# Will this change to a Trainium2 kernel pass its check?

The kernel runs 3 model parts in a row (opt350, modernb, gemma1b) on the 8 cores of one Trainium2 chip. It is written with Tile and Bass and kept as a source tree under src/, which a build step joins into one file. The check builds it, runs it in the instruction-level simulator with the race detector on, and compares the outputs with a reference. The source before the change passes.

## The change

~~~diff
--- a/src/common/consts.py
+++ b/src/common/consts.py
@@ -57,10 +57,12 @@
     return cx.vcols[:, first:first + n]
 def load_vectors(cx, lane, vectors):
     sem = cx.vec_sem[lane is cx.act]
-    for name, first, n in vectors:
+    def start(name, first, n):
         src = cx.ins[name]
         flat = src[:, :].flatten() if len(src.shape) == 2 else src[:]
         lane.eng.dma_start(out=cx.vrows[first:first + n, :], in_=flat.rearrange("(r f) -> r f", f=128)).then_inc(sem, 16)
+    for vector in vectors:
+        cx.stream.small.append(lambda v=vector: start(*v)) if lane is cx.sp else start(*vector)
     return (sem, 16 * len(vectors))
 def turn_vectors(cx, loaded, duo, first, end):
     pe, dve = cx.pe, cx.dve
--- a/src/common/stream.py
+++ b/src/common/stream.py
@@ -18,7 +18,7 @@
     def __init__(self, tc, lane):
         self.nc, self.lane = tc.nc, lane
         self.rings = {who: Ring(tc, f"stream_{who}", n) for who, n in ((ALL, RING), (ZERO, RING // 2), (OTHERS, RING // 2))}
-        self.flying = []
+        self.flying, self.small = [], []
         self.limit, self.size = START
     def pieces(self, dst, src):
         if dst.shape[0] > 16 and dst.shape[0] % 16:
@@ -49,7 +49,11 @@
         marks = [self.rings[ALL].next() for _ in pieces]
         for piece, pair in zip(pieces, marks):
             self.start(piece, pair, self.flying)
+            self.start_small(2)
         return [mark for mark, _ in marks]
+    def start_small(self, n=None):
+        for _ in range(len(self.small) if n is None else min(n, len(self.small))):
+            self.small.pop(0)()
     def load_by_rank(self, dst, src):
         marks = [self.rings[ALL].next() for _ in self.pieces(dst, src(0))]
         lane, before = self.lane, (self.lane.n, dict(self.lane.seen))
@@ -77,7 +81,8 @@
             for (dst, src, after), marks in zip(loads, plan[me]):
                 lane.see(*after)
                 for mark in after[1:]:
-                    lane.eng.wait_ge(*mark)
+                    if mark == after[0]:
+                        lane.eng.wait_ge(*mark)
                 for piece, pair in zip(self.pieces(dst, of(src, rank)), marks):
                     self.start(piece, pair, flying)
             left += [x for x in flying if x not in left]
--- a/src/gemma1b/layer.py
+++ b/src/gemma1b/layer.py
@@ -14,7 +14,6 @@
 Exp = mybir.ActivationFunctionType.Exp
 Gelu = mybir.ActivationFunctionType.Gelu_apprx_tanh
 def begin(cx, g):
-    plan.load_gain(cx, g)
     g.shared = shares(cx, g)
 def keys(cx, g, s, after):
     g.staged[s] = cx.stream.load(*plan.cache(cx, "k", s, g.kst[s][:]), after=after)
@@ -28,7 +27,6 @@
     g.pending = cache.start_turn(cx, g, cx.act, cx.act)
 def turn_between(cx, g):
     cache.finish_turn(cx, g, g.pending)
-WITH_MODERNB = 2
 AHEAD = 3
 LATE = 14
 def split(cx, g, zero, others):
@@ -37,17 +35,15 @@
         g.w[name] = g.w.get(name, []) + m
 def key_weights(cx, g, m, t, sent):
     modernb_plan.load(cx, m, 3, [sent])
-    values(cx, g, 1, [t.wo_free])
-    split(cx, g, [("wv", (*plan.rows(cx, "w_v", g.wv), [t.up_free]))],
-          [("wgate", x) for x in plan.share(cx, g, "wgate", [t.down_free], 0, WITH_MODERNB)])
 def clear(cx, g, t):
     cache.clear_values(cx, g, [t.wo_free])
 def turn_rest(cx, g):
     cache.turn_keys(cx, g, cx.dve, cx.act)
 def attention_weights(cx, g, m, t, sent):
     modernb_plan.load(cx, m, 4, [sent])
-    split(cx, g, [(f"w{x}", (*plan.rows(cx, f"w_{x}", getattr(g, f"w{x}")), [t.down_free])) for x in "kq"],
-          [("wgate", x) for x in plan.share(cx, g, "wgate", [], WITH_MODERNB)])
+    split(cx, g, [(f"w{x}", (*plan.rows(cx, f"w_{x}", getattr(g, f"w{x}")), [t.up_free, t.down_free])) for x in "vqk"],
+          [("wgate", x) for x in plan.share(cx, g, "wgate", [t.down_free])])
+    values(cx, g, 1, [t.wo_free])
     values(cx, g, 0, g.keys_turned)
 def last_weights(cx, g, m, mark):
     wo, src = plan.rows(cx, "w_o", g.wo[:])
--- a/src/gemma1b/plan.py
+++ b/src/gemma1b/plan.py
@@ -86,9 +86,10 @@
 def projections(cx, t, names):
     return {n: rows(cx, f"w_{n[1:]}", getattr(t, n)[:]) for n in names}
 def load_gain(cx, t):
-    for q in range(4):
+    def start(q):
         src = cx.ins["gemma1b_g_m2"][q * OUT4:(q + 1) * OUT4].unsqueeze(0).to_broadcast([32, OUT4])
         cx.sp.eng.dma_start(out=t.gain4[32 * q:32 * q + 32, :], in_=src).then_inc(cx.gain_sem, 16)
+    cx.stream.small += [lambda q=q: start(q) for q in range(4)]
     t.gain_in = (cx.gain_sem, 64)
 def share(cx, t, name, after, lo=0, hi=9, zero=False):
     tile, src = getattr(t, name), cx.ins[f"gemma1b_w_{name[1:]}"]
--- a/src/modernb/bands.py
+++ b/src/modernb/bands.py
@@ -3,9 +3,10 @@
 from src.modernb.config import HALF, KT, OWN, REACH, WIN
 ALU = mybir.AluOpType
 def load_turns(cx, t):
-    for i, name in enumerate(("modernb_cos", "modernb_sin")):
+    def start(i, name):
         src = cx.ins[name][:, :].rearrange("(p k) i -> p (k i)", k=3)
         cx.sp.eng.dma_start(out=t.turnrows[:, i, :], in_=src).then_inc(cx.turn_sem, 16)
+    cx.stream.small += [lambda: start(0, "modernb_cos"), lambda: start(1, "modernb_sin")]
     return (cx.turn_sem, 32)
 def build(cx, t, edge):
     pool = cx.pool
--- a/src/modernb/plan.py
+++ b/src/modernb/plan.py
@@ -57,7 +57,7 @@
     t.yT = m.place("m_yT", "act", 29152, [128, KT, OWN])
     m.expose(*t.kv, t.first, t.last, t.mine, t.y1)
     return t
-BATCHES = ((), (("wk", 0, 6), ("wv", 0, 6), ("wq", 0, 2)), (("wq", 2, 6), ("wgate", 0, 4)),
+BATCHES = ((), (("wk", 0, 6), ("wv", 0, 6)), (("wq", 0, 6), ("wgate", 0, 4)),
            (("wgate", 4, 6), ("wup", 0, 6)), (("wo", 0, 6), ("wdown", 0, 9),))
 def load(cx, t, batch, after=()):
     for name, lo, hi in BATCHES[batch]:
--- a/src/opt350/layer.py
+++ b/src/opt350/layer.py
@@ -19,6 +19,7 @@
     small()
     cx.later_vec = load_vectors(cx, cx.sp, LATER_VECTORS)
     t.w.update(cx.stream.run({**plan.up_loads(cx, t, 0, 2), **plan.down_loads(cx, t, 0)}))
+    cx.stream.start_small()
     build_consts(cx)
     t.masks = build_masks(cx, t)
     t.w["xown"] = plan.load_own(cx, t)
--- a/src/schedule.py
+++ b/src/schedule.py
@@ -29,7 +29,7 @@
     flat = lambda x: x[:, :, :].rearrange("p a c -> p (a c)")
     with exchange.alltoall(cx, t.heads, lambda r: t.mixT[:, 96 * r:96 * r + 96]) as heads:
         with section(cx, "opt350_heads"):
-            opt.begin(cx, t, lambda: modernb.tables(cx, m))
+            opt.begin(cx, t, lambda: (modernb.tables(cx, m), gemma_plan.load_gain(cx, g)))
             modernb.begin(cx, m)
             build_consts32(cx)
             gemma.begin(cx, g)
~~~

## Review

Nothing has been printed yet besides the diff. The hunks in src/common/stream.py drop a wait on marks other than the first and add a list of deferred small loads. What do the after lists, the marks and the ring semaphores mean there, and which waits remain after the change?

~~~text
$ cat -n src/common/stream.py | sed -n '1,80p'
1	RING = 16
2	FULL = (7 << 18, 1 << 18)
3	START = (6 << 18, 1 << 19)
4	RUN = 8192
5	ZERO, OTHERS, ALL = "zero", "others", "all"
6	def cuts(n, parts):
7	    at = [n * i // parts for i in range(parts + 1)]
8	    return list(zip(at, at[1:]))
9	class Ring:
10	    def __init__(self, tc, name, n):
11	        self.sems = [tc.alloc_semaphore(f"{name}{i}") for i in range(n)]
12	        self.count = 0
13	    def next(self):
14	        turn, slot = divmod(self.count, len(self.sems))
15	        self.count += 1
16	        return (self.sems[slot], 16 * (turn + 1)), (self.sems[slot], 16 * turn)
17	class Stream:
18	    def __init__(self, tc, lane):
19	        self.nc, self.lane = tc.nc, lane
20	        self.rings = {who: Ring(tc, f"stream_{who}", n) for who, n in ((ALL, RING), (ZERO, RING // 2), (OTHERS, RING // 2))}
21	        self.flying = []
22	        self.limit, self.size = START
23	    def pieces(self, dst, src):
24	        if dst.shape[0] > 16 and dst.shape[0] % 16:
25	            even = dst.shape[0] - dst.shape[0] % 16
26	            return [piece for cut in (slice(0, even), slice(even, dst.shape[0])) for piece in self.pieces(dst[cut], src[cut])]
27	        if len(dst.shape) == 2:
28	            return [(dst, src, 2 * dst.shape[0] * dst.shape[1])]
29	        rows, tiles, width = dst.shape
30	        out = []
31	        for left, right in cuts(width, -(-2 * width // RUN)):
32	            size = 2 * rows * tiles * (right - left)
33	            for lo, hi in cuts(tiles, min(-(-size // self.size), tiles)):
34	                out.append((dst[:, lo:hi, left:right], src[:, lo:hi, left:right], size * (hi - lo) // tiles))
35	        return out
36	    def start(self, piece, marks, flying):
37	        dst, src, size = piece
38	        mark, before = marks
39	        if before[1]:
40	            self.lane.see(before)
41	        flying[:] = [x for x in flying if x[0] != before]
42	        while sum(n for _, n in flying) + size > self.limit:
43	            self.lane.see(flying.pop(0)[0])
44	        self.lane.eng.dma_start(out=dst, in_=src, max_dma_last_dim=RUN).then_inc(*mark[:1], 16)
45	        flying.append((mark, size))
46	    def load(self, dst, src, after=()):
47	        self.lane.see(*after)
48	        pieces = self.pieces(dst, src)
49	        marks = [self.rings[ALL].next() for _ in pieces]
50	        for piece, pair in zip(pieces, marks):
51	            self.start(piece, pair, self.flying)
52	        return [mark for mark, _ in marks]
53	    def load_by_rank(self, dst, src):
54	        marks = [self.rings[ALL].next() for _ in self.pieces(dst, src(0))]
55	        lane, before = self.lane, (self.lane.n, dict(self.lane.seen))
56	        for arm in self.nc.switch_core_id([lane.eng], n=128):
57	            lane.n, lane.seen, flying = before[0], dict(before[1]), list(self.flying)
58	            for piece, pair in zip(self.pieces(dst, src(arm.logical % 8)), marks):
59	                self.start(piece, pair, flying)
60	        self.flying = flying
61	        return [mark for mark, _ in marks]
62	    def split(self, zero=(), others=()):
63	        of = lambda src, rank: src(rank) if callable(src) else src
64	        plan = {who: [[self.rings[who].next() for _ in self.pieces(dst, of(src, who == OTHERS))] for dst, src, _ in loads]
65	                for who, loads in ((ZERO, zero), (OTHERS, others))}
66	        lane, before, left = self.lane, (self.lane.n, dict(self.lane.seen)), []
67	        for arm in self.nc.switch_core_id([lane.eng], n=128):
68	            lane.n, lane.seen = before[0], dict(before[1])
69	            rank = arm.logical % 8
70	            me, loads, other = (ZERO, zero, OTHERS) if rank == 0 else (OTHERS, others, ZERO)
71	            raised = {}
72	            for mark, start in (pair for marks in plan[other] for pair in marks):
73	                raised[mark[0].num] = (start if mark[0].num not in raised else raised[mark[0].num][0], mark)
74	            for (sem, start), (_, end) in raised.values():
75	                lane.eng.wait_ge(sem, start).then_inc(sem, end - start)
76	            flying = list(self.flying)
77	            for (dst, src, after), marks in zip(loads, plan[me]):
78	                lane.see(*after)
79	                for mark in after[1:]:
80	                    lane.eng.wait_ge(*mark)
~~~

The stream file shows that split calls lane.see(*after) and then, before the change, wait_ge for after[1:] (lines 78-80); load calls see alone. What see does was not shown. Where is see defined, and where are the lists of waits, the free marks and the affected semaphores set in src/?

~~~text
$ grep -rnE 'def see|class Lane|up_free|down_free|wo_free|gain_in|gain_sem|turn_sem|vec_sem|later_vec|load_turns|load_gain' src
src/opt350/layer.py:20:    cx.later_vec = load_vectors(cx, cx.sp, LATER_VECTORS)
src/opt350/layer.py:45:        t.wo_free = marks[-1]
src/opt350/layer.py:63:        t.up_free = cx.pe.last()
src/opt350/layer.py:71:        early, t.down_free = down(cx, t, t.w, acc, t.hid_own)
src/gemma1b/layer.py:17:    plan.load_gain(cx, g)
src/gemma1b/layer.py:40:    values(cx, g, 1, [t.wo_free])
src/gemma1b/layer.py:41:    split(cx, g, [("wv", (*plan.rows(cx, "w_v", g.wv), [t.up_free]))],
src/gemma1b/layer.py:42:          [("wgate", x) for x in plan.share(cx, g, "wgate", [t.down_free], 0, WITH_MODERNB)])
src/gemma1b/layer.py:44:    cache.clear_values(cx, g, [t.wo_free])
src/gemma1b/layer.py:49:    split(cx, g, [(f"w{x}", (*plan.rows(cx, f"w_{x}", getattr(g, f"w{x}")), [t.down_free])) for x in "kq"],
src/gemma1b/layer.py:57:          [("wo", (wo, src, [m.kv_used])), *share("wup", [m.up_free]), *share("wdown", [m.picked], 0, AHEAD)])
src/gemma1b/plan.py:88:def load_gain(cx, t):
src/gemma1b/plan.py:91:        cx.sp.eng.dma_start(out=t.gain4[32 * q:32 * q + 32, :], in_=src).then_inc(cx.gain_sem, 16)
src/gemma1b/plan.py:92:    t.gain_in = (cx.gain_sem, 64)
src/gemma1b/cache.py:48:    dve.see(t.gain_in)
src/modernb/layer.py:14:    m.tables = bands.load_turns(cx, m)
src/modernb/layer.py:26:        cx.marks["vcols"] = turn_vectors(cx, cx.later_vec, cx.side.take(cx.pe), N_FIRST, N_ROWS)
src/modernb/layer.py:73:    m.up_free = cx.pe.last()
src/modernb/bands.py:5:def load_turns(cx, t):
src/modernb/bands.py:8:        cx.sp.eng.dma_start(out=t.turnrows[:, i, :], in_=src).then_inc(cx.turn_sem, 16)
src/modernb/bands.py:9:    return (cx.turn_sem, 32)
src/schedule.py:48:        opt.up_own(cx, t, lambda sent: (gemma.keys(cx, g, 0, [sent, t.east_free]), gemma.keys(cx, g, 1, [t.wo_free]),
src/common/core.py:21:        self.vec_sem = [tc.alloc_semaphore("vec_sp"), tc.alloc_semaphore("vec_act")]
src/common/core.py:23:        self.gain_sem = tc.alloc_semaphore("gain")
src/common/core.py:24:        self.turn_sem = tc.alloc_semaphore("turn")
src/common/lanes.py:1:class Lane:
src/common/lanes.py:13:    def see(self, *marks):
src/common/consts.py:59:    sem = cx.vec_sem[lane is cx.act]
~~~

The grep places see at src/common/lanes.py:13, up_free and down_free at src/opt350/layer.py:63 and 71, and the call of load_gain that the diff removes at src/gemma1b/layer.py:17. What instruction does see emit, and does it cover several marks of different semaphores?

~~~text
$ cat -n src/common/lanes.py | sed -n '1,60p'
1	class Lane:
2	    def __init__(self, tc, engine, name):
3	        self.eng = engine
4	        self.sem = tc.alloc_semaphore(name)
5	        self.n = 0
6	        self.seen = {}
7	    def tick(self, inst):
8	        inst.then_inc(self.sem, 1)
9	        self.n += 1
10	        return (self.sem, self.n)
11	    def last(self):
12	        return (self.sem, self.n)
13	    def see(self, *marks):
14	        for mark in marks:
15	            if isinstance(mark, list):
16	                self.see(*mark)
17	                continue
18	            sem, count = mark
19	            if count > self.seen.get(sem.num, 0):
20	                self.eng.wait_ge(sem, count)
21	                self.seen[sem.num] = count
22	    def do(self, inst):
23	        mark = self.tick(inst)
24	        self.see(mark)
25	        return mark
~~~

By the first grep, wo_free, up_free and down_free are set in src/opt350/layer.py. In what order does begin issue the small and the large loads, and what work do wo_free, up_free and down_free mark there?

~~~text
$ cat -n src/opt350/layer.py | sed -n '1,80p'
1	from src.common.consts import FIRST_VECTORS, LATER_VECTORS, build_consts, load_vectors
2	from src.common.section import section
3	from src.common.power import Sqrt
4	from src.common.stream import FULL
5	from src.common.ahead import load_table, warm
6	from src.opt350 import plan
7	from src.opt350.attention import attention
8	from src.opt350.causal import build_masks
9	from src.opt350.ffn import add_peers, down, down_turned, hidden_own, hidden_peers, open_down, own_base
10	from src.opt350.project import first_norm, open_projection, out_projection
11	from src.opt350.second_norm import rest as norm_rest
12	from src.opt350.second_norm import second_norm, spread_rows
13	def begin(cx, t, small):
14	    cx.read_pids(cx.dve)
15	    t.loaded = cx.stream.run(plan.qkv_loads(cx, t))
16	    cx.stream.limit, cx.stream.size = FULL
17	    t.w = cx.stream.run(plan.small_loads(cx, t))
18	    t.w["wo"] = plan.load_out(cx, t)
19	    small()
20	    cx.later_vec = load_vectors(cx, cx.sp, LATER_VECTORS)
21	    t.w.update(cx.stream.run({**plan.up_loads(cx, t, 0, 2), **plan.down_loads(cx, t, 0)}))
22	    build_consts(cx)
23	    t.masks = build_masks(cx, t)
24	    t.w["xown"] = plan.load_own(cx, t)
25	    t.vec = load_vectors(cx, cx.act, FIRST_VECTORS)
26	    dve = cx.dve
27	    dve.tick(dve.eng.memset(t.shift[:], 0.0))
28	    t.ones = dve.tick(dve.eng.memset(t.v[:, :, :, 64:65], 1.0))
29	def heads(cx, t):
30	    attention(cx, t)
31	def open_project(cx, t):
32	    load_table(cx, Sqrt)
33	    t.open = cx.ring.take(cx.pe)
34	    mark = open_projection(cx, t, t.w, t.open[1])
35	    warm(cx, 5, cx.ring.peek(cx.pe))
36	    return mark
37	def spread_gains(cx, t, spare):
38	    out_projection(cx, t, t.w, t.open[1], 0)
39	    cx.ring.take(cx.pe, spare)
40	    spread_rows(cx, t)
41	def project(cx, t):
42	    with section(cx, "opt350_project"):
43	        r, acc = t.open
44	        marks = out_projection(cx, t, t.w, acc, 1)
45	        t.wo_free = marks[-1]
46	        warm(cx, 9, cx.side.take(cx.pe))
47	        open_down(cx, t, cx.side.duo, t.w)
48	        s, duo = cx.ring.take(cx.pe)
49	        t.x1 = first_norm(cx, t, acc, marks, duo)
50	        warm(cx, 5, cx.ring.peek(cx.pe))
51	        cx.ring.give(r, t.scaled[0], t.scaled[1])
52	        cx.ring.give(s, *t.x1)
53	def up_own(cx, t, loads):
54	    with section(cx, "opt350_up_own", cx.sp, by_lanes=[t.hidT]):
55	        cx.pe.see(*t.x1)
56	        t.hid_own = hidden_own(cx, t, t.w)
57	        loads(t.hid_own[-1])
58	def peers(cx, t, idle):
59	    with section(cx, "opt350_peers", by_lanes=[t.hidT]):
60	        idle()
61	        own_base(cx, t, cx.duos[3])
62	        t.hid_peers = hidden_peers(cx, t)
63	        t.up_free = cx.pe.last()
64	        down_turned(cx, t, t.w, 0, t.hid_peers)
65	def peers_rest(cx, t):
66	    with section(cx, "opt350_peers_rest", by_lanes=[t.hidT]):
67	        down_turned(cx, t, t.w, 1, t.hid_peers)
68	def down_own(cx, t, loads, waiting, norming):
69	    acc = cx.duos[3]
70	    with section(cx, "opt350_down_own", by_lanes=[t.hidT, t.y0], apart=[cx.act]):
71	        early, t.down_free = down(cx, t, t.w, acc, t.hid_own)
72	        loads(early)
73	        waiting()
74	        marks = add_peers(cx, t, acc)
75	        second_norm(cx, t, acc, marks)
76	        norming()
77	        warm(cx, 8)
78	def rest(cx, t):
79	    norm_rest(cx, t)
~~~

Lane.see waits for every mark whose count exceeds the recorded one and records it (lines 18-21), so it does cover several semaphores. In begin, small (line 19) and the later vectors (line 20) come after the streamed loads of lines 15 and 17 and before the up and down loads of line 21; wo_free, up_free and down_free are set at 45, 63 and 71. At which points does src/schedule.py call key_weights and attention_weights, relative to these marks?

~~~text
$ cat -n src/schedule.py | sed -n '1,80p'
1	from src.common import exchange
2	from src.common.arena import BF, F32
3	from src.common.consts import build_consts32, place_consts
4	from src.common.core import Core
5	from src.common.rings import Side
6	from src.common.section import section
7	from src.gemma1b import layer as gemma
8	from src.gemma1b import plan as gemma_plan
9	from src.modernb import layer as modernb
10	from src.modernb import plan as modernb_plan
11	from src.opt350 import layer as opt
12	from src.opt350 import plan as opt_plan
13	def gathered(cx, name, rows, width):
14	    tile = cx.nc.dram_tensor(name, [8 * rows, width], BF)
15	    return tile, [tile[r * rows:(r + 1) * rows, :] for r in range(1, 8)]
16	def store(cx, out, own, tile, rows):
17	    cx.nc.sync.dma_start(out=out[0:rows, :], in_=own[:])
18	    cx.nc.sync.dma_start(out=out[rows:8 * rows, :], in_=tile[rows:8 * rows, :], cond=cx.sp.pid == 0, max_dma_last_dim=4096)
19	def run(tc, ins, outs):
20	    nc = tc.nc
21	    cx = Core(tc, ins, outs)
22	    cx.side = Side(cx.duos[3])
23	    cx.stat = cx.mem.place("stat", "const", 7168, [128, 64], F32)
24	    place_consts(cx)
25	    t, m, g = opt_plan.place(cx), modernb_plan.place(cx), gemma_plan.place(cx)
26	    y0_in, y0_slots = gathered(cx, "y0_in", 96, 1024)
27	    y1_in, y1_slots = gathered(cx, "y1_in", 48, 768)
28	    acc = cx.duos[3]
29	    flat = lambda x: x[:, :, :].rearrange("p a c -> p (a c)")
30	    with exchange.alltoall(cx, t.heads, lambda r: t.mixT[:, 96 * r:96 * r + 96]) as heads:
31	        with section(cx, "opt350_heads"):
32	            opt.begin(cx, t, lambda: modernb.tables(cx, m))
33	            modernb.begin(cx, m)
34	            build_consts32(cx)
35	            gemma.begin(cx, g)
36	            opt.heads(cx, t)
37	        heads.send()
38	    tokens = [[flat(t.x1P[:, d, 4 * h:4 * h + 4, :]) for d in range(3)] for h in (0, 1)]
39	    sums = [[flat(x) for x in half] for half in t.part_in]
40	    with exchange.four(cx, tokens[0] + tokens[1] + sums[0] + sums[1], 2) as peers:
41	        modernb.constants(cx, m, lambda: opt.open_project(cx, t), lambda spare: opt.spread_gains(cx, t, spare), lambda sent: (
42	            t.w.update(cx.stream.run(opt_plan.down_loads(cx, t, 1), [sent])), modernb.weights(cx, m, 1, [])))
43	        opt.project(cx, t)
44	        for h in (0, 1):
45	            peers.send(tokens[h], [flat(t.x1T[:, 4 * h:4 * h + 4, :])] * 3)
46	    with exchange.gather(cx, g.x2all[:].rearrange("p r j c -> p r (j c)"), g.x2[:].rearrange("p j c -> p (j c)"),
47	                         "R p c -> S p R c") as x2:
48	        opt.up_own(cx, t, lambda sent: (gemma.keys(cx, g, 0, [sent, t.east_free]), gemma.keys(cx, g, 1, [t.wo_free]),
49	                                        modernb.weights(cx, m, 2, [])))
50	    with exchange.long(cx, [y0_slots, y1_slots]) as rows:
51	        opt.peers(cx, t, lambda: gemma.clear(cx, g, t))
52	    peers.send(sums[0], [flat(x) for x in t.part_out[0]])
53	    opt.peers_rest(cx, t)
54	    peers.send(sums[1], [flat(x) for x in t.part_out[1]])
55	    modernb.slots(cx, m)
56	    pieces = lambda x: [flat(x[:, 6 * h:6 * h + 6, :]) for h in (0, 1)]
57	    links = {-2: ([flat(m.kv[0])], [flat(m.last)]), -1: (pieces(m.kv[1]), pieces(m.mine)),
58	             1: (pieces(m.kv[2]), pieces(m.mine)), 2: ([flat(m.kv[3])], [flat(m.first)])}
59	    with exchange.neighbours(cx, links):
60	        opt.down_own(cx, t, lambda sent: gemma.key_weights(cx, g, m, t, sent), lambda: gemma.turn_waiting(cx, g),
61	                     lambda: gemma.turn_norming(cx, g))
62	        modernb.keys(cx, m, t.y0, t.y0_marks, lambda: gemma.turn_between(cx, g), lambda: opt.rest(cx, t))
63	    with exchange.from_zero(cx, g.got[:], [g.pack[:, r, :] for r in range(8)]):
64	        with section(cx, "modernb_to_gemma1b"):
65	            modernb.queries(cx, m, lambda: gemma.turn_rest(cx, g), lambda sent: gemma.attention_weights(cx, g, m, t, sent))
66	            modernb.windows(cx, m, acc)
67	            modernb.attention(cx, m, acc)
68	            modernb.feed(cx, m, acc, lambda: gemma.small(cx, g, m))
69	            gemma.tokens(cx, g, m)
70	    modernb.out(cx, m, acc)
71	    gemma.attention(cx, g)
72	    x2.send()
73	    rows.send([t.y0[:], m.y1[:]])
74	    x2.finish()
75	    quarter = [slice(288 * q, 288 * q + 288) for q in range(4)]
76	    with exchange.to_zero(cx, [[g.parts[16 * r:16 * r + 16, cut] for cut in quarter] for r in range(1, 8)],
77	                          [g.part_out[32 * q:32 * q + 16, :] for q in range(4)]):
78	        gemma.feed(cx, g)
79	    store(cx, outs[0], t.y0, y0_in, 96)
80	    store(cx, outs[1], m.y1, y1_in, 48)
~~~

The schedule shows key_weights inside opt.down_own (line 60, after down_free is set) and attention_weights inside modernb.queries (line 65), so both marks exist by then. How does split restore the lane's record after its arms, and does run reach the changed load that now starts the small transfers?

~~~text
$ cat -n src/common/stream.py | sed -n '76,110p'
76	            flying = list(self.flying)
77	            for (dst, src, after), marks in zip(loads, plan[me]):
78	                lane.see(*after)
79	                for mark in after[1:]:
80	                    lane.eng.wait_ge(*mark)
81	                for piece, pair in zip(self.pieces(dst, of(src, rank)), marks):
82	                    self.start(piece, pair, flying)
83	            left += [x for x in flying if x not in left]
84	        lane.n, lane.seen = before
85	        self.flying = [x for x in self.flying if x in left] + [x for x in left if x not in self.flying]
86	        return [[mark for mark, _ in marks] for who in (ZERO, OTHERS) for marks in plan[who]]
87	    def run(self, loads, after=()):
88	        return {name: self.load(dst, src, after) for name, (dst, src) in loads.items()}
~~~

The schedule places gemma.begin after opt.begin, while the changed load_gain is queued inside opt.begin. Where do gain4, the weight tiles wv, wk, wq, wgate and the key staging tiles lie, which waits guard them, and what does share return?

~~~text
$ cat -n src/gemma1b/plan.py | sed -n '1,80p'
1	from types import SimpleNamespace
2	from src.common.arena import F32
3	from src.gemma1b.config import BLK, D, E, FF, HALF, HID, HID4, KT, OUT4, OWN, TOK, ZERO_HID
4	SMALL = 4608
5	def place(cx):
6	    m = cx.mem
7	    t = SimpleNamespace(w={}, turned_keys=0, keys_turned=[], staged={}, values=[])
8	    t.kT = m.place("g_kT", "east", 0, [128, OWN, 2, BLK, 128])
9	    t.kst = [m.place(f"g_kst{s}", "eastmid", 17408 + 8704 * s, [128, BLK, E]) for s in range(OWN)]
10	    t.v = m.place("g_v", "eastmid", 26112, [128, OWN, BLK + 1, E])
11	    mlp = lambda tile: tile[:, 0:KT * HID].rearrange("p (j c) -> p j c", j=KT)
12	    t.wgate, t.wup = mlp(cx.up), mlp(cx.down)
13	    t.wdown = cx.low[0:HALF, 0:8 * D].rearrange("p (a n) -> p a n", a=8)
14	    view = lambda lo, n: cx.up[:, lo:lo + KT * n].rearrange("p (j c) -> p j c", j=KT)
15	    t.wk, t.wv, t.wq = view(0, E), view(KT * E, E), view(2 * KT * E, 1024)
16	    t.wo = m.place("g_wo", "west", 0, [128, 8, D])
17	    t.mine = m.place("g_mine", "west", 50688, [HALF, 2, 4, 32])
18	    t.x2all = m.place("g_x2all", "west", 51456, [128, 8, KT, OWN], F32)
19	    t.got = m.place("g_got", "west", 52224, [128, 36])
20	    t.some = m.place("g_some", "west", 51200, [128, 8], F32)
21	    t.other = m.place("g_other", "west", 51232, [128, 1], F32)
22	    t.gain4 = m.place("g_gain4", "const", 2432, [128, OUT4])
23	    at = SMALL
24	    def small(name, shape, dtype=F32):
25	        nonlocal at
26	        size = (4 if dtype is F32 else 2)
27	        for n in shape[1:]:
28	            size *= n
29	        out = m.place(f"g_{name}", "act", at, shape, dtype)
30	        at += -(-size // 32) * 32
31	        return out
32	    bf = cx.ones.dtype
33	    t.pack = small("pack", [128, 8, 36], bf)
34	    t.xq = small("xq", [128, KT, TOK], bf)
35	    t.xsq = small("xsq", [128, KT, TOK])
36	    t.xsum = small("xsum", [128, TOK])
37	    t.xsum6 = small("xsum6", [128, 6, TOK])
38	    t.part6 = small("part6", [128, 5, TOK], bf)
39	    t.wide6 = small("wide6", [128, 6, TOK])
40	    t.sq6 = small("sq6", [128, 5, 2, TOK])
41	    t.gain = small("gain", [128, 4, KT])
42	    t.gqk = small("gqk", [128, 5, 2])
43	    t.tail = small("tail", [1, 128], bf)
44	    t.x = small("x", [128, KT, OWN])
45	    t.xg1 = small("xg1", [128, KT, OWN])
46	    t.sq = small("sq", [128, KT, OWN])
47	    t.part2 = small("part2", [128, OWN], bf)
48	    t.rstd2 = small("rstd2", [128, OWN])
49	    t.qk = small("qk", [128, 5, 2, TOK])
50	    t.turn = small("turn", [128, 5, 2, TOK])
51	    t.turned = small("turned", [128, 5, 2, TOK])
52	    t.peak = small("peak", [128, 8])
53	    t.top = small("top", [8, 1])
54	    t.tops = small("tops", [8, OWN, BLK + 1, 4])
55	    t.pT = small("pT", [128, OWN, BLK + 1, 4], bf)
56	    t.sums = small("sums", [128, 8])
57	    t.rsum = small("rsum", [128, 8])
58	    t.mixT = small("mixT", [128, 8, OWN], bf)
59	    t.y = small("y", [128, KT, OWN])
60	    t.x2 = small("x2", [128, KT, OWN])
61	    t.sq2 = small("sq2", [128, 8, KT, OWN])
62	    t.xg = small("xg", [128, KT, 32], bf)
63	    t.part4 = small("part4", [128, 32])
64	    t.high = small("high", [128, KT, 32], bf)
65	    t.low = small("low", [128, KT, 32], bf)
66	    t.ms4 = small("ms4", [128, 1])
67	    t.rstd4 = small("rstd4", [128, 1])
68	    t.sumsq = small("sumsq", [128, 1])
69	    t.gelu = small("gelu", [128, HID4], bf)
70	    t.hid = small("hid", [128, HID4], bf)
71	    t.hidT = small("hidT", [HALF, 2, 128], bf)
72	    t.part_out = small("part_out", [128, OUT4], bf)
73	    t.parts = small("parts", [128, D], bf)
74	    t.sum8 = small("sum8", [128, 32], bf)
75	    t.sum4 = small("sum4", [128, 32])
76	    t.squares = small("squares", [128, OUT4], bf)
77	    t.yg = small("yg", [128, OUT4])
78	    t.y2 = small("y2", [128, OUT4], bf)
79	    assert at <= 26176, at
80	    m.expose(t.pack, t.got, t.x2, t.x2all, t.part_out, t.parts, t.y2)
~~~

split restores the lane's record after its arms (line 84) and run calls the changed load (line 88). wk, wv, wq and wgate of gemma1b all view cx.up (lines 12-15), gain4 is at const offset 2432, and kst at eastmid. What do share, values' cache views and the gain loads return and await below?

~~~text
$ cat -n src/gemma1b/plan.py | sed -n '80,125p'
80	    m.expose(t.pack, t.got, t.x2, t.x2all, t.part_out, t.parts, t.y2)
81	    return t
82	def cache(cx, name, s, tile):
83	    return (tile, cx.ins[f"gemma1b_{name}_past"][s, 0, :, :].rearrange("(p b) e -> p b e", b=BLK))
84	def rows(cx, name, tile):
85	    return (tile, cx.ins[f"gemma1b_{name}"][:, :].rearrange("(j p) n -> p j n", p=128))
86	def projections(cx, t, names):
87	    return {n: rows(cx, f"w_{n[1:]}", getattr(t, n)[:]) for n in names}
88	def load_gain(cx, t):
89	    for q in range(4):
90	        src = cx.ins["gemma1b_g_m2"][q * OUT4:(q + 1) * OUT4].unsqueeze(0).to_broadcast([32, OUT4])
91	        cx.sp.eng.dma_start(out=t.gain4[32 * q:32 * q + 32, :], in_=src).then_inc(cx.gain_sem, 16)
92	    t.gain_in = (cx.gain_sem, 64)
93	def share(cx, t, name, after, lo=0, hi=9, zero=False):
94	    tile, src = getattr(t, name), cx.ins[f"gemma1b_w_{name[1:]}"]
95	    first = lambda rank: (rank - 1) * HID if rank else FF - ZERO_HID
96	    n = ZERO_HID if zero else HID
97	    if name != "wdown":
98	        return [(tile[:, lo:hi, 0:n], lambda rank: src[:, first(rank):first(rank) + n].rearrange("(a p) n -> p a n", p=128)[:, lo:hi],
99	                 after)]
100	    full = n // HALF
101	    hi = min(hi, full)
102	    rows = lambda rank: src[first(rank):first(rank) + full * HALF, :].rearrange("(a p) n -> p a n", p=HALF)
103	    out = [(tile[:, lo:hi, :], lambda rank: rows(rank)[:, lo:hi, :], after)]
104	    if zero and n % HALF:
105	        at = FF - n % HALF
106	        out.append((tile[0:n % HALF, full:full + 1, :], src[at:FF, :].unsqueeze(1), after))
107	    return out
~~~

The lines of plan.py just requested continue the share question. The memory owners in opt350 and modernb are still unshown: which tiles are placed in const, eastmid, east and over cx.up or cx.low, where else is the lanes' seen record written, and which lines use WITH_MODERNB or the values marks?

~~~text
$ grep -rnE '"const",|"east|"stage|"up"|"mid|cx\.up\b|cx\.down\b|cx\.low\b|\.seen|WITH_MODERNB|g\.values|\.w\[|turnrows|cx\.vrows|def values|gain4' src
src/opt350/layer.py:18:    t.w["wo"] = plan.load_out(cx, t)
src/opt350/layer.py:24:    t.w["xown"] = plan.load_own(cx, t)
src/opt350/plan.py:8:    t.x = m.place("o_x", "east", 0, [128, BLK, D])
src/opt350/plan.py:9:    t.xT = m.place("o_xT", "east", 12 * K, [128, KT, TOK])
src/opt350/plan.py:10:    t.wq = m.place("o_wq", "east", 24 * K, [128, KT, 128])
src/opt350/plan.py:11:    t.wk = m.place("o_wk", "east", 26 * K, [128, KT, 128])
src/opt350/plan.py:12:    t.wv = m.place("o_wv", "east", 28 * K, [128, KT, 128])
src/opt350/plan.py:13:    t.wo = m.place("o_wo", "mid", 0, [128, KT, D])
src/opt350/plan.py:14:    cx.up = m.place("up", "up", 0, [128, 16 * K])
src/opt350/plan.py:15:    t.wup = cx.up[:, 0:8 * K].rearrange("p (j c) -> p j c", j=KT)
src/opt350/plan.py:16:    t.wdown = cx.up[:, 8 * K:16 * K].rearrange("p (j c) -> p j c", j=HT)
src/opt350/plan.py:30:    t.gm = m.place("o_gm", "const", 3072, [OWN + 1, 2, D])
src/opt350/plan.py:39:    t.y0 = m.place("o_y0", "eastmid", 44544, [OWN, D])
src/opt350/second_norm.py:7:        pe.see(t.w[f"gm{i}"])
src/opt350/qkv.py:38:def values(cx, t, c, i):
src/gemma1b/layer.py:21:def values(cx, g, s, after=()):
src/gemma1b/layer.py:22:    g.values += cx.stream.load(*plan.cache(cx, "v", s, g.v[:, s, 0:17, :]), after=after)
src/gemma1b/layer.py:31:WITH_MODERNB = 2
src/gemma1b/layer.py:37:        g.w[name] = g.w.get(name, []) + m
src/gemma1b/layer.py:42:          [("wgate", x) for x in plan.share(cx, g, "wgate", [t.down_free], 0, WITH_MODERNB)])
src/gemma1b/layer.py:50:          [("wgate", x) for x in plan.share(cx, g, "wgate", [], WITH_MODERNB)])
src/gemma1b/layer.py:77:        mix = att.weigh(cx, g, r, duo, shifted, [value, *g.values], lambda: load_table(cx, Sqrt))
src/gemma1b/layer.py:85:        cx.sp.see(g.w["wdown"])
src/gemma1b/plan.py:8:    t.kT = m.place("g_kT", "east", 0, [128, OWN, 2, BLK, 128])
src/gemma1b/plan.py:9:    t.kst = [m.place(f"g_kst{s}", "eastmid", 17408 + 8704 * s, [128, BLK, E]) for s in range(OWN)]
src/gemma1b/plan.py:10:    t.v = m.place("g_v", "eastmid", 26112, [128, OWN, BLK + 1, E])
src/gemma1b/plan.py:12:    t.wgate, t.wup = mlp(cx.up), mlp(cx.down)
src/gemma1b/plan.py:13:    t.wdown = cx.low[0:HALF, 0:8 * D].rearrange("p (a n) -> p a n", a=8)
src/gemma1b/plan.py:14:    view = lambda lo, n: cx.up[:, lo:lo + KT * n].rearrange("p (j c) -> p j c", j=KT)
src/gemma1b/plan.py:22:    t.gain4 = m.place("g_gain4", "const", 2432, [128, OUT4])
src/gemma1b/plan.py:91:        cx.sp.eng.dma_start(out=t.gain4[32 * q:32 * q + 32, :], in_=src).then_inc(cx.gain_sem, 16)
src/gemma1b/finish.py:36:    scaled = dve.tick(dve.eng.tensor_tensor(t.yg[:], banks[1], t.gain4[:], ALU.mult))
src/gemma1b/cache.py:49:    dve.tick(dve.eng.tensor_scalar_add(t.gain4[:], t.gain4[:], 1.0))
src/modernb/window.py:11:def values(cx, t, k, duo, ready):
src/modernb/plan.py:11:    cx.down = m.place("down", "down", 0, [128, 2 * KT * FF])
src/modernb/plan.py:12:    cx.low = m.place("low", "west", 27648, [128, (KT + HT) * D])
src/modernb/plan.py:13:    t.wo, t.wdown = view(cx.low, 0, KT, D), view(cx.low, KT * D, HT, D)
src/modernb/plan.py:14:    t.wgate, t.wup = view(cx.down, 0, KT, FF), view(cx.down, KT * FF, KT, FF)
src/modernb/plan.py:15:    t.mask = m.place("m_mask", "const", 7488, [128, WIN])
src/modernb/plan.py:16:    t.maskT = m.place("m_maskT", "const", 7840, [HALF, 2, OWN])
(76 lines in all)
~~~

For names other than wdown, share gives one load with the given after (lines 93-99). cx.up holds opt350 wup in elements 0:8K and wdown in 8K:16K; down_free must cover both readers, and this grep should show it. Which tiles are placed near gain4, vrows and turnrows, and who marks the end of the reads in down?

~~~text
$ grep -rnE 'place\(.*"(const|act)"|vrows|turnrows|def down\(|return .*last\(\)|t\.wdown|\bwup\b.*matmul|load_vectors\(' src
src/opt350/layer.py:20:    cx.later_vec = load_vectors(cx, cx.sp, LATER_VECTORS)
src/opt350/layer.py:25:    t.vec = load_vectors(cx, cx.act, FIRST_VECTORS)
src/opt350/causal.py:12:    return pool.last()
src/opt350/plan.py:16:    t.wdown = cx.up[:, 8 * K:16 * K].rearrange("p (j c) -> p j c", j=HT)
src/opt350/plan.py:17:    t.qT = m.place("o_qT", "act", 0, [128, TOK])
src/opt350/plan.py:18:    t.kT = m.place("o_kT", "act", 1536, [128, TOK])
src/opt350/plan.py:19:    t.v = m.place("o_v", "act", 3072, [128, BLK, 2, 65])
src/opt350/plan.py:20:    t.pT = m.place("o_pT", "act", 4672, [128, 2, 2688])
src/opt350/plan.py:21:    t.peak = m.place("o_peak", "act", 15424, [128, 16], F32)
src/opt350/plan.py:22:    t.shift = m.place("o_shift", "act", 15488, [128, BLK, 128])
src/opt350/plan.py:23:    t.aug = m.place("o_aug", "act", 17024, [128, TOK])
src/opt350/plan.py:24:    t.mix = m.place("o_mix", "act", 18560, [128, BLK, 2, 64])
src/opt350/plan.py:25:    t.rsum = m.place("o_rsum", "act", 20096, [128, BLK, 2], F32)
src/opt350/plan.py:26:    t.mixT = m.place("o_mixT", "act", 20160, [128, TOK])
src/opt350/plan.py:27:    t.mask_s = m.place("o_mask_s", "act", 28 * K, [128, 2, 128])
src/opt350/plan.py:28:    t.mask_t = m.place("o_mask_t", "act", 28 * K + 512, [128, 2, 128])
src/opt350/plan.py:29:    t.pick = m.place("o_pick", "act", 29 * K, [128, 2, 128])
src/opt350/plan.py:30:    t.gm = m.place("o_gm", "const", 3072, [OWN + 1, 2, D])
src/opt350/plan.py:32:    t.heads = m.place("o_heads", "act", 21696, [128, KT, OWN])
src/opt350/plan.py:34:    t.xn = m.place("o_xn", "act", 0, [OWN, D])
src/opt350/plan.py:35:    t.x1T = m.place("o_x1T", "act", 2 * K, [128, KT, OWN])
src/opt350/plan.py:36:    t.x1P = m.place("o_x1P", "act", 3584, [128, 3, KT, OWN])
src/opt350/plan.py:37:    t.hidT = m.place("o_hidT", "act", 8448, [128, HT, 4 * OWN])
src/opt350/plan.py:38:    t.x1g = m.place("o_x1g", "act", 8448, [128, 5, OWN], F32)
src/opt350/plan.py:40:    t.part_out = [[m.place(f"o_part_out{h}{d}", "act", 17408 + 768 * (3 * h + d), [128, 4, OWN]) for d in range(3)]
src/opt350/plan.py:42:    t.part_in = [[m.place(f"o_part_in{h}{d}", "act", 23552 + 768 * (3 * h + d), [128, 4, OWN]) for d in range(3)]
src/opt350/plan.py:44:    t.tmp = m.place("o_tmp", "act", 3584, [OWN, D], F32)
src/opt350/plan.py:73:    return {f"wdown{c}": (t.wdown[:, c * 4:(c + 1) * 4, :], w[:, c * 4:(c + 1) * 4, :])}
src/opt350/ffn.py:47:def down(cx, t, w, acc, ready):
src/opt350/ffn.py:54:            last = pe.eng.matmul(acc[0:OWN, cut], lhsT=t.hidT[:, m, 0:OWN], rhs=t.wdown[:, m, cut], start=False, stop=False)
src/opt350/ffn.py:68:                last = pe.eng.matmul(out, lhsT=t.wdown[:, m, c * 128:(c + 1) * 128], rhs=t.hidT[:, m, OWN:4 * OWN],
src/gemma1b/mlp.py:66:def down(cx, t, w, ready):
src/gemma1b/mlp.py:73:                                 rhs=t.wdown[:, a, q * OUT4:(q + 1) * OUT4], start=a == 0, stop=a == 7)
src/gemma1b/plan.py:13:    t.wdown = cx.low[0:HALF, 0:8 * D].rearrange("p (a n) -> p a n", a=8)
src/gemma1b/plan.py:22:    t.gain4 = m.place("g_gain4", "const", 2432, [128, OUT4])
src/gemma1b/plan.py:29:        out = m.place(f"g_{name}", "act", at, shape, dtype)
src/modernb/layer.py:18:    m.edge = cx.mem.place("m_edge", "act", 30 * 1024, [128, 512])
src/modernb/mlp.py:28:def down(cx, t, w, acc, ready):
src/modernb/mlp.py:34:            last = pe.eng.matmul(acc[:, c * OWN:(c + 1) * OWN], lhsT=t.wdown[:, m, c * 128:(c + 1) * 128],
src/modernb/plan.py:13:    t.wo, t.wdown = view(cx.low, 0, KT, D), view(cx.low, KT * D, HT, D)
(100 lines in all)
~~~

The part of this look-up that is printed shows gain4, but neither turnrows nor vrows. In the changed BATCHES, modernb wq 0:2 moves from batch 1 to batch 2. Where are m.wk, m.wv and m.wq placed, what do they overlay, and how does load wait and record its marks?

~~~text
$ cat -n src/modernb/plan.py | sed -n '6,75p'
6	    t = SimpleNamespace(w={})
7	    t.wk = m.place("m_wk", "west", 0, [128, KT, D])
8	    t.wv = m.place("m_wv", "west", 9216, [128, KT, D])
9	    t.wq = m.place("m_wq", "west", 18432, [128, KT, D])
10	    view = lambda tile, lo, tiles, n: tile[:, lo:lo + tiles * n].rearrange("p (j c) -> p j c", j=tiles)
11	    cx.down = m.place("down", "down", 0, [128, 2 * KT * FF])
12	    cx.low = m.place("low", "west", 27648, [128, (KT + HT) * D])
13	    t.wo, t.wdown = view(cx.low, 0, KT, D), view(cx.low, KT * D, HT, D)
14	    t.wgate, t.wup = view(cx.down, 0, KT, FF), view(cx.down, KT * FF, KT, FF)
15	    t.mask = m.place("m_mask", "const", 7488, [128, WIN])
16	    t.maskT = m.place("m_maskT", "const", 7840, [HALF, 2, OWN])
17	    t.sel = m.place("m_sel", "const", 8032, [12, KT, HALF])
18	    t.cosT = m.place("m_cosT", "const", 9088, [128, OWN], F32)
19	    t.sinT = m.place("m_sinT", "const", 9280, [128, OWN], F32)
20	    t.rot = m.place("m_rot", "const", 9472, [128, 128])
21	    t.sign = m.place("m_sign", "const", 9728, [128, 1], F32)
22	    t.kv = [m.place(f"m_kv{i}", "act", 17408 + 1280 * i, [128, 2 * KT, (EDGE, OWN, OWN, EDGE)[i]]) for i in range(4)]
23	    t.first = m.place("m_first", "act", 15360, [128, 2 * KT, EDGE])
24	    t.last = m.place("m_last", "act", 15872, [128, 2 * KT, EDGE])
25	    t.h = m.place("m_h", "act", 0, [96, D])
26	    t.hT = m.place("m_hT", "act", 1536, [128, KT, OWN])
27	    t.kb = m.place("m_kb", "act", 2112, [128, KT, OWN])
28	    t.k1 = m.place("m_k1", "act", 2688, [128, KT, OWN], F32)
29	    t.k2 = m.place("m_k2", "act", 3840, [128, KT, OWN], F32)
30	    t.qb = m.place("m_qb", "act", 4992, [128, KT, OWN])
31	    t.q1 = m.place("m_q1", "act", 5568, [128, KT, OWN], F32)
32	    t.q2 = m.place("m_q2", "act", 6720, [128, KT, OWN], F32)
33	    t.mine = m.place("m_mine", "act", 7936, [128, 2 * KT, OWN])
34	    t.qT = m.place("m_qT", "act", 9088, [128, KT, OWN])
35	    t.win = m.place("m_win", "act", 9728, [128, 2 * KT, WIN])
36	    t.turns = m.place("m_turns", "act", 34880, [16, 2, 3, 128])
37	    t.turnrows = m.place("m_turnrows", "act", 36416, [16, 2, 96])
38	    t.v = m.place("m_v", "act", 31 * 1024, [HALF, 2, 12, 65])
39	    t.pT = m.place("m_pT", "act", 22528, [HALF, 12 * 96 + 64])
40	    t.mix = m.place("m_mix", "act", 24960, [128, KT, 64])
41	    t.mixT = m.place("m_mixT", "act", 25728, [128, KT, OWN])
42	    t.neg = m.place("m_neg", "act", 14080, [128, KT], F32)
43	    t.shift = m.place("m_shift", "act", 14112, [128, KT, 2])
44	    t.aug = m.place("m_aug", "act", 27712, [12, 2, KT, OWN])
45	    t.rsum = m.place("m_rsum", "act", 14080, [128, KT], F32)
46	    t.xT = m.place("m_xT", "act", 26752, [128, KT, OWN])
47	    t.c = m.place("m_c", "act", 25216, [128, KT, OWN], F32)
48	    t.cg = m.place("m_cg", "act", 3840, [128, KT, OWN], F32)
49	    t.vb = m.place("m_vb", "act", 2112, [128, KT, OWN])
50	    t.sqb = m.place("m_sqb", "act", 2688, [128, KT, OWN])
51	    t.wide = m.place("m_wide", "act", 27392, [128, OWN], F32)
52	    t.h2T = m.place("m_h2T", "act", 28576, [128, KT, OWN])
53	    t.gelu = m.place("m_gelu", "act", 27712, [128, HT, OWN])
54	    t.hidT = m.place("m_hidT", "act", 0, [128, HT, OWN])
55	    t.y1 = m.place("m_y1", "act", 1024, [OWN, D])
56	    t.y1T = m.place("m_y1T", "act", 2560, [128, KT, 16])
57	    t.yT = m.place("m_yT", "act", 29152, [128, KT, OWN])
58	    m.expose(*t.kv, t.first, t.last, t.mine, t.y1)
59	    return t
60	BATCHES = ((), (("wk", 0, 6), ("wv", 0, 6), ("wq", 0, 2)), (("wq", 2, 6), ("wgate", 0, 4)),
61	           (("wgate", 4, 6), ("wup", 0, 6)), (("wo", 0, 6), ("wdown", 0, 9),))
62	def load(cx, t, batch, after=()):
63	    for name, lo, hi in BATCHES[batch]:
64	        src = cx.ins[f"modernb_w_{name[1:]}"][:, :].rearrange("(j p) n -> p j n", p=128)
65	        t.w[name] = t.w.get(name, []) + cx.stream.load(getattr(t, name)[:, lo:hi, :], src[:, lo:hi, :], after)
66	        after = ()
~~~

gain4 starts at const 2432 and turnrows at act 36416; no printed neighbour reaches either, though only part of the 100 lines of that grep was printed and the place of vrows was not shown. modernb wq lies at west 18432 and its marks are appended by name. In src/opt350/ffn.py, which engine's mark is down_free, and does it follow the last read of cx.up in both down and down_turned?

~~~text
$ cat -n src/opt350/ffn.py | sed -n '14,76p'
14	    r, duo = ring.take(pe)
15	    marks = []
16	    for bank, lane in ((0, cx.act), (1, cx.dve)):
17	        pe.see(w[f"wup{bank}"])
18	        outs = [(4 * bank + i, duo[:, bank * 512 + i * OWN:bank * 512 + (i + 1) * OWN]) for i in range(4)]
19	        for hid, out in outs:
20	            for j in range(KT):
21	                last = pe.eng.matmul(out, lhsT=t.wup[:, j, hid * 128:(hid + 1) * 128], rhs=t.x1T[:, j, :], start=j == 0,
22	                                     stop=j == KT - 1)
23	        lane.see(pe.tick(last))
24	        marks += [relu(cx, t, lane, hid, slice(0, OWN), out) for hid, out in outs]
25	    ring.give(r, marks[3], marks[7])
26	    return marks
27	def hidden_peers(cx, t):
28	    pe, ring = cx.pe, cx.ring
29	    marks = []
30	    for tiles in (range(0, 6), range(6, HT)):
31	        banks = []
32	        for _ in tiles[::2]:
33	            r, duo = ring.take(pe)
34	            banks += [(r, duo[:, 0:3 * OWN]), (r, duo[:, 512:512 + 3 * OWN])]
35	        for half in (0, 1):
36	            for hid, (r, out) in zip(tiles, banks):
37	                for j in range(4 * half, 4 * half + 4):
38	                    last = pe.eng.matmul(out, lhsT=t.wup[:, j, hid * 128:(hid + 1) * 128], rhs=t.x1P[:, :, j, :],
39	                                         start=j == 0, stop=j == KT - 1)
40	                if half:
41	                    lane = (cx.act, cx.dve)[hid % 2]
42	                    lane.see(pe.tick(last))
43	                    marks.append(relu(cx, t, lane, hid, slice(OWN, 4 * OWN), out))
44	                    if hid % 2:
45	                        ring.give(r, *marks[-2:])
46	    return marks
47	def down(cx, t, w, acc, ready):
48	    pe = cx.pe
49	    for n in (0, 1):
50	        cut = slice(n * 512, (n + 1) * 512)
51	        for m in range(HT):
52	            if n == 0:
53	                pe.see(ready[m], w[f"wdown{m // 4}"])
54	            last = pe.eng.matmul(acc[0:OWN, cut], lhsT=t.hidT[:, m, 0:OWN], rhs=t.wdown[:, m, cut], start=False, stop=False)
55	            if n == 0 and m == 2:
56	                early = pe.tick(last)
57	    return early, pe.tick(last)
58	def down_turned(cx, t, w, h, ready):
59	    pe, act, dve, ring = cx.pe, cx.act, cx.dve, cx.ring
60	    for g in (0, 2):
61	        r, duo = ring.take(pe)
62	        ends = []
63	        for bank, lane in ((0, act), (1, dve)):
64	            c = 4 * h + g + bank
65	            out = duo[:, bank * 512:bank * 512 + 3 * OWN]
66	            for m in range(HT):
67	                pe.see(ready[m], w[f"wdown{m // 4}"])
68	                last = pe.eng.matmul(out, lhsT=t.wdown[:, m, c * 128:(c + 1) * 128], rhs=t.hidT[:, m, OWN:4 * OWN],
69	                                     start=m == 0, stop=m == HT - 1)
70	            lane.see(pe.tick(last))
71	            copy = lane.eng.copy if lane is act else lane.eng.tensor_copy
72	            for d in range(3):
73	                mark = lane.tick(copy(t.part_out[h][d][:, g + bank, :], out[:, d * OWN:(d + 1) * OWN]))
74	            ends.append(mark)
75	        ring.give(r, *ends)
76	def open_down(cx, t, acc, w):
~~~

down returns pe.tick of its last matmul (ffn.py line 57), so down_free is a PE mark taken after all matmuls of down, and up_free is an earlier PE mark (layer.py line 63). The place of vrows and the readers of modernb wq were not shown and stay open. Does the check accept the changed kernel?

## Verdict

1. The change queues small loads between streamed pieces, moves load_gain earlier, moves modernb wq 0:2, gemma1b wv, the first wgate part and V-cache 1 later, and drops a wait in split. 2. Lost wait: lane.see (lanes.py 13-21) waits for each mark not yet recorded, so the wait_ge for after[1:] repeated it. split resets the record at the start of each arm (stream.py 68), so each arm waits itself. 3. cx.up: wv, wk, wq and wgate overlay opt350 wup and wdown (gemma1b/plan.py 12-15, opt350/plan.py 14-16). up_free is a PE mark after hidden_peers, down_free the PE mark of the last matmul in down (ffn.py 57), later on the same engine, and it guards wgate too. 4. Counts: the small transfers into gain4 and turnrows keep semaphores and totals of 64 and 32; start_small() empties the list before build_consts. With more pieces, a ring slot is reused after its earlier mark (stream.py 36-41), and the other arm raises by end minus start (71-75). 5. Blocking: the moved gemma1b weight and V-cache 1 loads wait for wo_free, up_free and down_free, set before modernb.queries (schedule.py 43-65), and modernb wq 0:2 moves to batch 2, started with an empty after list (schedule.py 49), so no cycle shows. 6. Memory: gain4 (const 2432) and turnrows (act 36416) meet no printed neighbour. Open: the place of vrows and the reader of wq 0:2, likely only in modernb.keys or queries, after batch 2. 7. The dropped wait weighs most and comes out closed.

Forecast: passes.

## The check

~~~text
tile_stack_opt350_modernb_gemma1b.py: 51 modules, 2459 lines
Relative error of output 0 in the simulator: 3.932e-03
Relative error of output 1 in the simulator: 6.167e-03
Relative error of output 2 in the simulator: 8.863e-03
1 passed
~~~

## What the pass rests on

The changed kernel passed. With the wait_ge gone for marks of after[1:] that differ from the first, the order of split's loads rests on lane.see(*after) and on the waits already recorded when it is called. Which lists do the callers of split in src/gemma1b/layer.py now pass, and what ordered waits stand ahead of each on the same queue?

~~~text
$ cat -n src/gemma1b/layer.py | sed -n '14,72p'
14	Exp = mybir.ActivationFunctionType.Exp
15	Gelu = mybir.ActivationFunctionType.Gelu_apprx_tanh
16	def begin(cx, g):
17	    g.shared = shares(cx, g)
18	def keys(cx, g, s, after):
19	    g.staged[s] = cx.stream.load(*plan.cache(cx, "k", s, g.kst[s][:]), after=after)
20	def values(cx, g, s, after=()):
21	    g.values += cx.stream.load(*plan.cache(cx, "v", s, g.v[:, s, 0:17, :]), after=after)
22	def turn_waiting(cx, g):
23	    cache.turn_keys(cx, g, cx.dve)
24	def turn_norming(cx, g):
25	    for _ in range(2):
26	        cache.turn_keys(cx, g, cx.act, cx.act)
27	    g.pending = cache.start_turn(cx, g, cx.act, cx.act)
28	def turn_between(cx, g):
29	    cache.finish_turn(cx, g, g.pending)
30	AHEAD = 3
31	LATE = 14
32	def split(cx, g, zero, others):
33	    marks = cx.stream.split([load for _, load in zero], [load for _, load in others])
34	    for (name, _), m in zip([*zero, *others], marks):
35	        g.w[name] = g.w.get(name, []) + m
36	def key_weights(cx, g, m, t, sent):
37	    modernb_plan.load(cx, m, 3, [sent])
38	def clear(cx, g, t):
39	    cache.clear_values(cx, g, [t.wo_free])
40	def turn_rest(cx, g):
41	    cache.turn_keys(cx, g, cx.dve, cx.act)
42	def attention_weights(cx, g, m, t, sent):
43	    modernb_plan.load(cx, m, 4, [sent])
44	    split(cx, g, [(f"w{x}", (*plan.rows(cx, f"w_{x}", getattr(g, f"w{x}")), [t.up_free, t.down_free])) for x in "vqk"],
45	          [("wgate", x) for x in plan.share(cx, g, "wgate", [t.down_free])])
46	    values(cx, g, 1, [t.wo_free])
47	    values(cx, g, 0, g.keys_turned)
48	def last_weights(cx, g, m, mark):
49	    wo, src = plan.rows(cx, "w_o", g.wo[:])
50	    share = lambda name, *args, **kw: [(name, x) for x in plan.share(cx, g, name, *args, **kw)]
51	    split(cx, g, [("wo", (wo[:, 0:4], src[:, 0:4], [m.kv_used])), ("wo", (wo[:, 4:8], src[:, 4:8], LATE * [mark])),
52	                  *share("wgate", [], zero=True), *share("wup", [], zero=True), *share("wdown", [], zero=True)],
53	          [("wo", (wo, src, [m.kv_used])), *share("wup", [m.up_free]), *share("wdown", [m.picked], 0, AHEAD)])
54	def small(cx, g, m):
55	    cx.pool.see(m.h2_mark)
56	    cache.clear_new(cx, g)
57	    cache.gains(cx, g)
58	def tokens(cx, g, m):
59	    work = lambda: heads(cx, g, m.y1T, project_tokens(cx, g, g.w, m.y1T, [m.picked]))
60	    mark, _ = on_rank_zero(cx, (cx.pe, cx.act, cx.dve), work)
61	    last_weights(cx, g, m, mark)
62	def attention(cx, g):
63	    with section(cx, "gemma1b_attention"):
64	        load_table(cx, Exp)
65	        q = g.got[:, 0:16].rearrange("p (f h c) -> p f h c", f=2, h=4)
66	        k, v = (g.got[:, at:at + 4].rearrange("p (f c) -> p f c", f=2) for at in (16, 20))
67	        x = g.got[:, 24:36].rearrange("p (j c) -> p j c", j=6)
68	        cx.dve.tick(cx.dve.eng.tensor_copy(g.x[:, 0:6, :], x))
69	        cx.dve.tick(cx.dve.eng.tensor_copy(g.x[:, 6:9, :], x[:, 0:3, :]))
70	        r, duo, full = att.scores(cx, g, q, k, g.keys_turned)
71	        value = new_value(cx, g, v, [])
72	        shifted = att.peak(cx, g, duo, full)
~~~

The previous lines list two of the callers of split in gemma1b. Where are the marks that they pass set, on which engine, and where in modernb are last_weights and attention_weights started relative to them?

~~~text
$ grep -rnE 'kv_used|m\.up_free|\.picked|last_weights|gemma\.small|loads\(|weights\(|\bsent\b' src
src/opt350/layer.py:15:    t.loaded = cx.stream.run(plan.qkv_loads(cx, t))
src/opt350/layer.py:17:    t.w = cx.stream.run(plan.small_loads(cx, t))
src/opt350/layer.py:21:    t.w.update(cx.stream.run({**plan.up_loads(cx, t, 0, 2), **plan.down_loads(cx, t, 0)}))
src/opt350/layer.py:58:        loads(t.hid_own[-1])
src/opt350/layer.py:73:        loads(early)
src/opt350/plan.py:47:def qkv_loads(cx, t):
src/opt350/plan.py:53:def small_loads(cx, t):
src/opt350/plan.py:68:def up_loads(cx, t, lo, hi):
src/opt350/plan.py:71:def down_loads(cx, t, c):
src/gemma1b/layer.py:36:def key_weights(cx, g, m, t, sent):
src/gemma1b/layer.py:37:    modernb_plan.load(cx, m, 3, [sent])
src/gemma1b/layer.py:42:def attention_weights(cx, g, m, t, sent):
src/gemma1b/layer.py:43:    modernb_plan.load(cx, m, 4, [sent])
src/gemma1b/layer.py:48:def last_weights(cx, g, m, mark):
src/gemma1b/layer.py:51:    split(cx, g, [("wo", (wo[:, 0:4], src[:, 0:4], [m.kv_used])), ("wo", (wo[:, 4:8], src[:, 4:8], LATE * [mark])),
src/gemma1b/layer.py:53:          [("wo", (wo, src, [m.kv_used])), *share("wup", [m.up_free]), *share("wdown", [m.picked], 0, AHEAD)])
src/gemma1b/layer.py:59:    work = lambda: heads(cx, g, m.y1T, project_tokens(cx, g, g.w, m.y1T, [m.picked]))
src/gemma1b/layer.py:61:    last_weights(cx, g, m, mark)
src/modernb/layer.py:28:        loads(mark)
src/modernb/layer.py:33:def weights(cx, m, batch, after):
src/modernb/layer.py:41:        m.kv_used = qkv.keys_values(cx, m, m.w, [mark], [])
src/modernb/layer.py:46:    loads(m.q_used)
src/modernb/layer.py:73:    m.up_free = cx.pe.last()
src/modernb/layer.py:74:    m.picked = mlp.down(cx, m, m.w, acc, hid)
src/modernb/mlp.py:41:    cx.act.see(t.picked)
src/schedule.py:41:        modernb.constants(cx, m, lambda: opt.open_project(cx, t), lambda spare: opt.spread_gains(cx, t, spare), lambda sent: (
src/schedule.py:42:            t.w.update(cx.stream.run(opt_plan.down_loads(cx, t, 1), [sent])), modernb.weights(cx, m, 1, [])))
src/schedule.py:48:        opt.up_own(cx, t, lambda sent: (gemma.keys(cx, g, 0, [sent, t.east_free]), gemma.keys(cx, g, 1, [t.wo_free]),
src/schedule.py:49:                                        modernb.weights(cx, m, 2, [])))
src/schedule.py:60:        opt.down_own(cx, t, lambda sent: gemma.key_weights(cx, g, m, t, sent), lambda: gemma.turn_waiting(cx, g),
src/schedule.py:65:            modernb.queries(cx, m, lambda: gemma.turn_rest(cx, g), lambda sent: gemma.attention_weights(cx, g, m, t, sent))
src/schedule.py:68:            modernb.feed(cx, m, acc, lambda: gemma.small(cx, g, m))
src/common/exchange.py:59:        self.cx, self.cc, self.sent = cx, cc, 0
src/common/exchange.py:61:        here, read = self.cc.sems[self.sent], self.cc.sems[-1]
src/common/exchange.py:62:        self.sent += 1
src/common/exchange.py:70:            self.cc.wait_inc(read, 16 * len(slots), acquire_for_writing=sources, block_collective=self.sent % 2 == 0)
~~~

src/gemma1b/layer.py line 44 passes up_free and down_free; line 51 passes fourteen equal marks, whose waits the changed test keeps; line 53 passes m.up_free for wup over cx.down and m.picked for wdown over cx.low, each as a list of one mark. Does the kernel fail when lane.see(*after) in split goes?

For wup and wdown in last_weights, lane.see(*after) in split is the wait on m.up_free and m.picked. Without it, cores 1 to 7 start gemma1b wup into cx.down and wdown into cx.low as soon as the queue allows, while PE still reads modernb wgate, wup and wo from the same bytes. The race detector should then report an unordered write against those matmul reads.

~~~diff
--- a/src/common/stream.py
+++ b/src/common/stream.py
@@ -79,7 +79,6 @@
                 lane.eng.wait_ge(sem, start).then_inc(sem, end - start)
             flying = list(self.flying)
             for (dst, src, after), marks in zip(loads, plan[me]):
-                lane.see(*after)
                 for mark in after[1:]:
                     if mark == after[0]:
                         lane.eng.wait_ge(*mark)
~~~

The build likely accepts the kernel and the run ends with a data race on a core other than 0, between an SP transfer into cx.down or cx.low and a PE read of a modernb weight.

~~~text
tile_stack_opt350_modernb_gemma1b.py: 51 modules, 2458 lines
E   concourse.bass_interp.WorkerRaceCondition: Worker process crashed during simulation: 2 (exit code 1), 3 (exit code 1), 4 (exit code 1), 5 (exit code 1), 6 (exit code 1), 7 (exit code 1), 8 (exit code 1)
E   Worker 2 raised bass_rust.RaceCondition: Single-core race (core 1)
E   READ(timed_kernel/low_154) without proper synchronization with prior op WRITE(timed_kernel/low_154) that updates stream_others2 to 64, but this READ only waited on stream_others2 >= 0. The prior op is SDMA packets on HWDGE queue of SP (qSPDynamicHW) engines 0,1,2,3,4,5,6,7,8,9,10,11,12,13,14,15 (#138 on engine 0).
E   Prior Instruction I-22660 :  SP DMACopy wait:S[stream_others3]>=48 out=[dt.bfloat16@timed_kernel/low_154_set:[[11520, 112], [1, 1152]]] in=[dt.bfloat16@gemma1b_w_down_set:[[1152, 112], [1, 1152]]] queue=qSPDynamicHW mode=Copy oob_is_err=True cce_op=AluOpType.bypass single_packet=False ant_dge_precooked=True  update:S[stream_others2]+=16 layer=timed_kernel
E   Current Instruction I-18757 :  PE Matmult wait:S[act]>=79 out=[dt.float32@duo3_set:[[1024, 128], [1, 48]]] in=[dt.bfloat16@timed_kernel/m_mixT_184_set:[[288, 128], [1, 48]], dt.bfloat16@timed_kernel/low_154_set:[[11520, 128], [1, 128]]] start_tensor_calc=False stop_tensor_calc=False tile_size=(128, 128) tile_position=(0, 0)  layer=timed_kernel
E   Prior WRITE AP: PhysicalAccessPattern(ap=[[11520, 112], [1, 1152]], offset=0, dtype=dt.bfloat16, dynamic_ap_info=None, memref='timed_kernel/low_154', memsetref='timed_kernel/low_154_set', shape_register=None, bass_ap=None)
E   Current READ AP: PhysicalAccessPattern(ap=[[11520, 128], [1, 128]], offset=0, dtype=dt.bfloat16, dynamic_ap_info=None, memref='timed_kernel/low_154', memsetref='timed_kernel/low_154_set', shape_register=None, bass_ap=None)
E   Shadow view of prior WRITE:1286
E   Shadow view of current READ:1544
E   Prior Instruction Traceback:
E     File "test_sim_stack_opt350_modernb_gemma1b.py", line 1161, in test_tile_stack_opt350_modernb_gemma1b
E       _rtest()
E     File "test_sim_stack_opt350_modernb_gemma1b.py", line 867, in test_tile_stack_opt350_modernb_gemma1b
E       _ret = tile_stack_opt350_modernb_gemma1b_kernel(tc, ins, outs)
E     File "src/main.py:8, in tile_stack_opt350_modernb_gemma1b_kernel
E       schedule__run(tc, ins, outs)
E     File "src/schedule.py:69, in schedule__run
E       gemma1b_layer__tokens(cx, g, m)
E     File "src/gemma1b/layer.py:61, in gemma1b_layer__tokens
E       gemma1b_layer__last_weights(cx, g, m, mark)
E     File "src/gemma1b/layer.py:51, in gemma1b_layer__last_weights
E       gemma1b_layer__split(cx, g, [("wo", (wo[:, 0:4], src[:, 0:4], [m.kv_used])), ("wo", (wo[:, 4:8], src[:, 4:8], gemma1b_layer__LATE * [mark])),
E     File "src/gemma1b/layer.py:33, in gemma1b_layer__split
E       marks = cx.stream.split([load for _, load in zero], [load for _, load in others])
E     File "src/common/stream.py:86, in split
E       self.start(piece, pair, flying)
E     File "src/common/stream.py:44, in start
E       self.lane.eng.dma_start(out=dst, in_=src, max_dma_last_dim=common_stream__RUN).then_inc(*mark[:1], 16)
E   Current Instruction Traceback:
E     File "test_sim_stack_opt350_modernb_gemma1b.py", line 1161, in test_tile_stack_opt350_modernb_gemma1b
E       _rtest()
E     File "test_sim_stack_opt350_modernb_gemma1b.py", line 867, in test_tile_stack_opt350_modernb_gemma1b
E       _ret = tile_stack_opt350_modernb_gemma1b_kernel(tc, ins, outs)
E     File "src/main.py:8, in tile_stack_opt350_modernb_gemma1b_kernel
E       schedule__run(tc, ins, outs)
E     File "src/schedule.py:67, in schedule__run
E       modernb_layer__attention(cx, m, acc)
E     File "src/modernb/layer.py:66, in modernb_layer__attention
E       m.heads_free = modernb_project__add_heads(cx, m, m.w, acc, modernb_mix__mix(cx, m, [*p, *v, m.pad]))
E     File "src/modernb/project.py:15, in modernb_project__add_heads
E       last = pe.eng.matmul(acc[:, i * modernb_config__OWN:(i + 1) * modernb_config__OWN], lhsT=t.wo[:, j, i * 128:(i + 1) * 128], rhs=t.mixT[:, j],
E   caused by RuntimeError: in instruction I-18757: OpDebugInfo(OpDebugInfoData { op_name: None, tensorizer_id: None, filename: Some("tile_stack_opt350_modernb_gemma1b.py"), lineno: Some(1465), bass_funcname: Some("modernb_project__add_heads"), kernel_name: Some("test_tile_stack_opt350_modernb_gemma1b:timed_kernel"), 
E   (The other workers' errors are in this exception's `raised`, and on stderr.)
1 failed
~~~

## Why

In src/common/stream.py, split calls lane.see(*after) before each load. By src/common/lanes.py lines 13-21, see waits for every mark above the recorded count, so for the list of up_free and down_free in attention_weights a second wait_ge would only repeat a wait. The changed kernel passed without it. The try that also took out lane.see(*after) ended in a RaceCondition on core 1: the SP transfer of gemma1b wdown into low was unordered with a PE read of modernb wo. That load has a list of one mark, m.picked, so the reported race does not test the two-mark list, and the runs do not isolate the moved batches or the deferred small loads. In these runs, split's loads held with lane.see(*after) in place; without it, the wdown load raced with a matmul.

Read before the verdict: src/common/stream.py:1-80, src/common/lanes.py:1-60, src/opt350/layer.py:1-80, src/schedule.py:1-80, src/common/stream.py:76-110, src/gemma1b/plan.py:1-80, src/gemma1b/plan.py:80-125, src/modernb/plan.py:6-75, src/opt350/ffn.py:14-76.
